# Will this change to a Trainium2 kernel pass its check?

The kernel runs 3 model parts in a row (ditxl, bertb, codegen350) on the 8 cores of one Trainium2 chip. It is written with Tile and Bass and kept as a source tree under src/, which a build step joins into one file. The check builds it, runs it in the instruction-level simulator with the race detector on, and compares the outputs with a reference. The source before the change passes.

## The change

~~~diff
--- a/src/bertb/attn.py
+++ b/src/bertb/attn.py
@@ -34,7 +34,7 @@
     return c.a.bank(3 + half)[0:MY_T, 0 : 6 * (E + 1)].rearrange("p (h e) -> p h e", h=6)
 def mix_pe(c, half):
     if half == 0:
-        c.pe.wait_ge(c.s.bv_in, 48)
+        c.pe.wait_ge(c.s.bv_in, 16)
     c.pe.wait_ge(c.s.bt_ev, 3 * half + 3)
     for s in range(3):
         for i in range(6):
--- a/src/bertb/layer.py
+++ b/src/bertb/layer.py
@@ -2,10 +2,12 @@
 from src.bertb import attn, loads, mlp, proj, qkv
 from src.codegen350 import loads as codegen, prep
 from src.ditxl import mlp as ditxl
-SENDS = 16
+SENDS = 18
 PE = "S0 S1 S2 S3 T0 S4 T1 S5 T2 X0 T3 T4 T5 X1"
 DVE = "S0 S1 S2 T0 S3 T1 S4 T2 S5 T3 X0 T4 T5 X1"
 def run(c):
+    loads.vectors(c)
+    qkv.values_sp(c)
     loads.late(c)
     codegen.run(c)
     qkv.pool(c)
@@ -23,7 +25,6 @@
     prep.keys_pe(c, range(0, 6))
     mlp.columns_pe(c)
     prep.keys_pe(c, range(6, 12))
-    qkv.values(c)
     for m in range(6):
         attn.exp_act(c, m)
     mlp.up_act(c)
--- a/src/bertb/loads.py
+++ b/src/bertb/loads.py
@@ -10,16 +10,16 @@
 def early(c):
     w = {n: c.x[f"bertb_w_{n}"][:, :].rearrange("(k p) c -> p k c", p=128) for n in ("q", "k", "v", "o", "up")}
     c.sp.wait_ge(c.s.q_pe, 10)
+    c.sp.wait_ge(c.s.m_pe, 3)
+    c.sp.wait_ge(c.s.rx_h2c, PER_SEND)
     for i, n in enumerate("qkv"):
         issue(c, AT[n], c.a["bw_qkv"][:, i, :, :], w[n])
     issue(c, AT["o"], c.a["bw_o"][:], w["o"])
-    c.sp.wait_ge(c.s.m_pe, 3)
-    c.sp.wait_ge(c.s.rx_h2, PER_SEND)
     issue(c, AT["up"], c.a["bw_up"][:], w["up"])
-def late(c):
+def vectors(c):
     for n in VECTORS:
         issue(c, AT[n], c.a[n][:], c.x[f"bertb_{KEYS[n]}"][:].partition_broadcast(MY_T))
+def late(c):
     c.sp.wait_ge(c.s.rx_k, PER_SEND)
-    c.sp.wait_ge(c.s.rx_v, PER_SEND)
     issue(c, AT["down"], c.a["bw_down"][:], c.x["bertb_w_down"][:, :].rearrange("(k p) c -> p k c", p=128))
 
--- a/src/bertb/plan.py
+++ b/src/bertb/plan.py
@@ -13,7 +13,7 @@
     ]],
     "act": [[
         ("dy_stays", (128, 1152), BF),
-        ("bxT", (128, KT * MY_T), BF), ("bqT", (128, KT, 64), BF), ("bkT", (128, KT * MY_T), BF), ("bv", (MY_T, D), BF),
+        ("bxT", (128, KT * MY_T), BF), ("bqT", (128, KT, 64), BF), ("bkT", (128, KT * MY_T), BF), ("bv", (MY_T, HEADS, E + 1), BF),
         ("bnmax", (128, 6), F32), ("brinv", (MY_T, HEADS), F32), ("bmixT", (128, KT * MY_T), BF),
         ("bx1", (MY_T, D), F32), ("bt", (MY_T, D), F32), ("bxn", (MY_T, D), BF), ("bx1T", (128, KT * MY_T), BF), ("bhidT", (128, HM * MY_T), BF),
         ("bst", (MY_T, 24), F32), ("bmv", (MY_T, 2), F32), ("brstd", (MY_T, 1), F32),
--- a/src/bertb/qkv.py
+++ b/src/bertb/qkv.py
@@ -3,7 +3,7 @@
 from src.common.arena import BF
 from src.common.blocks import by_tiles, transposes
 from src.common.stream import landed
-from src.bertb.config import CHUNK, COL_K, COL_Q, D, HEADS, KT, MY_T, SCALE
+from src.bertb.config import CHUNK, COL_K, COL_Q, D, E, HEADS, KT, MY_T, SCALE
 from src.bertb.loads import AT
 ALU = mybir.AluOpType
 def columns(c, first, n):
@@ -11,7 +11,7 @@
 def tiles(ap):
     return ap.rearrange("p (m t) -> p m t", t=MY_T)
 def v_all(c):
-    return c.a.dram("bv_dram", (8 * MY_T, D), BF)
+    return c.a.dram("bv_dram", (8 * MY_T, HEADS * (E + 1)), BF)
 def pe(c):
     a, s, pe = c.a, c.s, c.pe
     pe.wait_ge(s.f_dve, 2)
@@ -42,26 +42,26 @@
     for n in (0, 1):
         v.wait_ge(s.bq_pe, 3 + n)
         at = slice(CHUNK * n, CHUNK * n + CHUNK)
-        v.tensor_tensor(a["bv"][:, at], a.bank(3 + n)[0:MY_T, 0:CHUNK], a["bbv"][:, at], ALU.add).then_inc(s.bq_dve, 1)
+        ps, bias = (t.rearrange("p (h e) -> p h e", e=E) for t in (a.bank(3 + n)[0:MY_T, 0:CHUNK], a["bbv"][:, at]))
+        v.tensor_tensor(a["bv"][:, 6 * n : 6 * n + 6, 0:E], ps, bias, ALU.add).then_inc(s.bq_dve, 1)
     v.wait_ge(s.bq_pe, 5)
     v.wait_ge(s.b_pool, 1)
     v.scalar_tensor_tensor(a["bqT"][:, :, 0:MY_T], tiles(a.bank(2)[:, 0 : KT * MY_T]), SCALE, columns(c, COL_Q, KT), op0=ALU.mult, op1=ALU.add).then_inc(s.bq_dve, 1)
 def pool(c):
     a, s, g = c.a, c.s, c.pool
     g.memset(a["bqT"][:], 0.0)
-    g.memset(a["bv_all"][:, :, :, 64:65], 1.0).then_inc(s.b_pool, 1)
+    g.memset(a["bv"][:, :, E : E + 1], 1.0).then_inc(s.b_pool, 1)
     g.wait_ge(s.bq_dve, 2)
     exchange.gather(c, a["bkT_all"][:], a["bkT"][:], s.rx_k)
     g.wait_ge(s.bq_dve, 4)
-    exchange.send(c, v_all(c)[:, :], a["bv"][:], s.rx_v, repeat="R p f -> S (R p) f")
+    exchange.send(c, v_all(c)[:, :], a["bv"][:].rearrange("p h e -> p (h e)"), s.rx_v, repeat="R p f -> S (R p) f")
+    g.wait_ge(s.rx_k, exchange.PER_SEND)
+    g.wait_ge(s.rx_v, exchange.PER_SEND)
 def residual(c):
     a, g, s = c.a, c.pool, c.s
     g.wait_ge(*landed(c, AT["bbo"]))
     g.tensor_tensor(a["bx1"][:], a["dy"][0:MY_T, 0:D], a["bbo"][:], ALU.add).then_inc(s.b_pool, 1)
-def values(c):
-    c.act.wait_ge(c.s.rx_v, exchange.PER_SEND)
-    c.act.wait_ge(c.s.b_pool, 1)
-    for s in range(3):
-        src = v_all(c)[128 * s : 128 * s + 128, :].rearrange("p (h e) -> p h e", h=HEADS)
-        c.act.dma_start(out=c.a["bv_all"][:, s, :, 0:64], in_=src).then_inc(c.s.bv_in, 16)
+def values_sp(c):
+    c.sp.wait_ge(c.s.rx_v, exchange.PER_SEND)
+    c.sp.dma_start(out=c.a["bv_all"][:], in_=v_all(c)[:, :].rearrange("(s p) (h e) -> p s h e", p=128, h=HEADS)).then_inc(c.s.bv_in, 16)
 
--- a/src/codegen350/layer.py
+++ b/src/codegen350/layer.py
@@ -1,5 +1,5 @@
 from src.codegen350 import attn, mlp, prep, qkv
-SENDS = 18
+SENDS = 20
 def run(c):
     qkv.pool(c)
     mlp.pool(c)
--- a/src/ditxl/layer.py
+++ b/src/ditxl/layer.py
@@ -2,7 +2,7 @@
 from src.common.order import steps
 from src.bertb import loads as bertb
 from src.ditxl import attn, gates, ln1, loads, mlp, mod, proj, qkv
-SENDS = 11
+SENDS = 13
 ATTN_PE = "Q0 Q1 S0 S1 Q2 T0 S2 Q3 T1 S3 V0 V1 T2 S4 V2 V3 T3 S5 V4 V5 T4 S6 T5 S7 M X0 T6 S8 T7 S9 T8 S10 T9 S11 T10 T11 X1"
 ATTN_ACT = "Q0 E0 Q2 E1 E2 V0 V1 E3 V2 V3 E4 V4 V5 E5 E6 E7 E8 E9 E10 E11"
 ATTN_DVE = "Q1 S0 S1 T0 S2 Q3 T1 S3 T2 S4 T3 S5 T4 S6 T5 S7 M X0 T6 S8 T7 S9 T8 S10 N T9 S11 T10 T11 X1"
@@ -27,9 +27,9 @@
     gates.pool(c)
     attn.mix_send(c, 1)
     proj.pool_residual(c)
+    mlp.pad(c)
     proj.pool_rstd(c)
     proj.send(c)
-    mlp.pad(c)
     mlp.residual(c)
     mlp.down_send(c)
     c.pool.wait_ge(c.s.tx, SENDS * c.pool.remote_dma_broadcast_local_sem_inc)
--- a/src/ditxl/mlp.py
+++ b/src/ditxl/mlp.py
@@ -9,21 +9,30 @@
     return slice(CHUNK * n, CHUNK * n + CHUNK)
 def up_pe(c):
     h2 = c.a["dh2_all"][:].rearrange("p r (k t) -> p r k t", k=KT)
+    def product(n, k):
+        m, half = divmod(n, 2)
+        w = c.a["dw_up"][:, k, 128 * m : 128 * m + HT[m]]
+        return c.pe.matmul(c.a.bank(n % 8)[0 : HT[m], 0:CHUNK], w, h2[:, 4 * half : 4 * half + 4, k, :], start=k == 0, stop=k == KT - 1)
     c.pe.wait_ge(*landed(c, AT["w_up"]))
-    c.pe.wait_ge(c.s.rx_h2, exchange.PER_SEND)
+    c.pe.wait_ge(c.s.p_dve, 7)
+    c.pe.wait_ge(c.s.p_act, 2)
+    for piece, rx in enumerate((c.s.rx_h2a, c.s.rx_h2b, c.s.rx_h2c)):
+        c.pe.wait_ge(rx, exchange.PER_SEND)
+        if piece < 2:
+            for k in range(3 * piece, 3 * piece + 3):
+                for n in range(8):
+                    product(n, k)
     for n in range(10):
-        m, half = divmod(n, 2)
-        if n >= 4:
-            c.pe.wait_ge(c.s.u_act, n - 3)
-        for k in range(KT):
-            w = c.a["dw_up"][:, k, 128 * m : 128 * m + HT[m]]
-            last = c.pe.matmul(c.a.bank(n % 4)[0 : HT[m], 0:CHUNK], w, h2[:, 4 * half : 4 * half + 4, k, :], start=k == 0, stop=k == KT - 1)
+        if n >= 8:
+            c.pe.wait_ge(c.s.u_act, n - 7)
+        for k in range(6 if n < 8 else 0, KT):
+            last = product(n, k)
         last.then_inc(c.s.u_pe, 1)
 def up_act(c):
     for n in range(10):
         m, half = divmod(n, 2)
         c.act.wait_ge(c.s.u_pe, n + 1)
-        ps = c.a.bank(n % 4)[0 : HT[m], 0:CHUNK].rearrange("p (r c t) -> p r c t", r=4, c=6)
+        ps = c.a.bank(n % 8)[0 : HT[m], 0:CHUNK].rearrange("p (r c t) -> p r c t", r=4, c=6)
         out = c.a["dhidT"][0 : HT[m], m, :].rearrange("p (c r t) -> p r c t", c=6, r=8)[:, 4 * half : 4 * half + 4]
         bias = c.a["cols"][0 : HT[m], COL_UP + m : COL_UP + m + 1]
         c.act.activation(out, ps, AF.Gelu_apprx_tanh, bias=bias).then_inc(c.s.u_act, 1)
--- a/src/ditxl/proj.py
+++ b/src/ditxl/proj.py
@@ -6,6 +6,7 @@
 from src.ditxl.loads import AT
 ALU, AF = mybir.AluOpType, mybir.ActivationFunctionType
 HALVES = (range(0, 5), range(5, KT))
+PIECES = (6, 7, 4)
 def at(n):
     return slice(CHUNK * n, CHUNK * n + CHUNK)
 def tile(k):
@@ -28,12 +29,25 @@
             last = c.pe.matmul(a.bank(1 + n)[0:MY_T, 0:CHUNK], a["dmixT"][:, tile(k)], a["dw_o"][:, k, at(n)], start=k == 0, stop=k == KT - 1)
         last.then_inc(s.p_pe, 1)
     c.pe.wait_ge(s.g_act, 6)
-    for i, ks in enumerate(HALVES):
-        for k in ks:
-            if k % 3 == 0:
-                c.pe.wait_ge(s.p_dve, 3 + k // 3)
-            last = transposes(c.nc, turned(c, 6 + i, ks)[:, tile(k - ks[0])], [a["dxn2"][:, 128 * k : 128 * k + 128]], a["perm"])
+    for n in range(3):
+        c.pe.wait_ge(s.p_dve, 3 + n)
+        ins = [a["dxn2"][:, 128 * k : 128 * k + 128] for k in range(3 * n, 3 * n + 3)]
+        for i, t in enumerate(ins):
+            last = transposes(c.nc, piece_bank(c, n)[:, tile(i)], [t], a["perm"])
         last.then_inc(s.p_pe, 1)
+def piece_bank(c, n):
+    return c.a.bank16(PIECES[n])[:, 0 : 3 * MY_T]
+def piece_out(c, n):
+    a = c.a
+    (c.act if n == 1 else c.dve).wait_ge(c.s.p_pe, 6 + n)
+    for i in range(3):
+        k = 3 * n + i
+        gain, bias = a["dmod"][:, 36 + k : 37 + k], a["dmod"][:, 27 + k : 28 + k]
+        if n == 1:
+            last = c.act.activation(a["dh2T"][:, tile(k)], piece_bank(c, n)[:, tile(i)], AF.Identity, bias=bias, scale=gain)
+        else:
+            last = c.dve.tensor_scalar(a["dh2T"][:, tile(k)], piece_bank(c, n)[:, tile(i)], gain, bias, op0=ALU.mult, op1=ALU.add)
+    last.then_inc(c.s.p_act if n == 1 else c.s.p_dve, 1)
 def pool_residual(c):
     c.pool.wait_ge(c.s.g_act, 3)
     for n in ("bo", "own1", "own0"):
@@ -62,22 +76,16 @@
     v.wait_ge(s.p_pool, 2)
     for n in range(3):
         norms.shift_scale(c.nc, a["dxn2"][:, at(n)], a["dx1"][:, at(n)], mv[:, 0:1], a["drstd"][0:MY_T, 0:1]).then_inc(s.p_dve, 1)
-    v.wait_ge(s.p_pe, 6)
-    for k in HALVES[0]:
-        gain, bias = a["dmod"][:, 36 + k : 37 + k], a["dmod"][:, 27 + k : 28 + k]
-        last = v.tensor_scalar(a["dh2T"][:, tile(k)], turned(c, 6, HALVES[0])[:, tile(k)], gain, bias, op0=ALU.mult, op1=ALU.add)
-    last.then_inc(s.p_dve, 1)
+    piece_out(c, 0)
+    piece_out(c, 2)
 def act(c):
     a, s = c.a, c.s
     c.act.wait_ge(s.p_pe, 2)
     c.act.copy(a["dmixT"][:, 5 * MY_T :], turned(c, 5, HALVES[1])).then_inc(s.p_act, 1)
-    c.act.wait_ge(s.p_pe, 7)
-    for k in HALVES[1]:
-        gain, bias = a["dmod"][:, 36 + k : 37 + k], a["dmod"][:, 27 + k : 28 + k]
-        last = c.act.activation(a["dh2T"][:, tile(k)], turned(c, 7, HALVES[1])[:, tile(k - 5)], AF.Identity, bias=bias, scale=gain)
-    last.then_inc(s.p_act, 1)
+    piece_out(c, 1)
 def send(c):
-    c.pool.wait_ge(c.s.p_dve, 6)
-    c.pool.wait_ge(c.s.p_act, 2)
-    exchange.gather(c, c.a["dh2_all"][:], c.a["dh2T"][:], c.s.rx_h2)
+    for n, (sem, count, rx) in enumerate(((c.s.p_dve, 6, c.s.rx_h2a), (c.s.p_act, 2, c.s.rx_h2b), (c.s.p_dve, 7, c.s.rx_h2c))):
+        c.pool.wait_ge(sem, count)
+        at = slice(3 * MY_T * n, 3 * MY_T * n + 3 * MY_T)
+        exchange.gather(c, c.a["dh2_all"][:, :, at], c.a["dh2T"][:, at], rx)
 
~~~

## Review

The change moves bertb value loads to the sync engine, renames rx_h2 into three semaphores, enlarges the bv tile and spreads ditxl up-projection over eight banks. Where do src/ lines name rx_h2, bv_in, bv_all, rx_v, rx_k, SENDS, dh2_all and u_act?

~~~text
$ grep -rnE 'rx_h2|bv_in|bv_all|rx_v|rx_k|SENDS|dh2_all|bv_dram|turned\(|HALVES|u_act|mlp\.pad|def pad' src
src/ditxl/proj.py:8:HALVES = (range(0, 5), range(5, KT))
src/ditxl/proj.py:13:def turned(c, bank, ks):
src/ditxl/proj.py:20:    for i, ks in enumerate(HALVES):
src/ditxl/proj.py:21:        transposes(c.nc, turned(c, 4 + i, ks), [mix[:, 128 * k : 128 * k + 128] for k in ks], a["id_b"]).then_inc(s.p_pe, 1)
src/ditxl/proj.py:31:    for i, ks in enumerate(HALVES):
src/ditxl/proj.py:35:            last = transposes(c.nc, turned(c, 6 + i, ks)[:, tile(k - ks[0])], [a["dxn2"][:, 128 * k : 128 * k + 128]], a["perm"])
src/ditxl/proj.py:50:    v.tensor_copy(a["dmixT"][:, 0 : 5 * MY_T], turned(c, 4, HALVES[0])).then_inc(s.p_dve, 1)
src/ditxl/proj.py:66:    for k in HALVES[0]:
src/ditxl/proj.py:68:        last = v.tensor_scalar(a["dh2T"][:, tile(k)], turned(c, 6, HALVES[0])[:, tile(k)], gain, bias, op0=ALU.mult, op1=ALU.add)
src/ditxl/proj.py:73:    c.act.copy(a["dmixT"][:, 5 * MY_T :], turned(c, 5, HALVES[1])).then_inc(s.p_act, 1)
src/ditxl/proj.py:75:    for k in HALVES[1]:
src/ditxl/proj.py:77:        last = c.act.activation(a["dh2T"][:, tile(k)], turned(c, 7, HALVES[1])[:, tile(k - 5)], AF.Identity, bias=bias, scale=gain)
src/ditxl/proj.py:82:    exchange.gather(c, c.a["dh2_all"][:], c.a["dh2T"][:], c.s.rx_h2)
src/ditxl/layer.py:5:SENDS = 11
src/ditxl/layer.py:32:    mlp.pad(c)
src/ditxl/layer.py:35:    c.pool.wait_ge(c.s.tx, SENDS * c.pool.remote_dma_broadcast_local_sem_inc)
src/ditxl/layer.py:47:    mod.silu_act(c)
src/ditxl/mlp.py:11:    h2 = c.a["dh2_all"][:].rearrange("p r (k t) -> p r k t", k=KT)
src/ditxl/mlp.py:13:    c.pe.wait_ge(c.s.rx_h2, exchange.PER_SEND)
src/ditxl/mlp.py:17:            c.pe.wait_ge(c.s.u_act, n - 3)
src/ditxl/mlp.py:29:        c.act.activation(out, ps, AF.Gelu_apprx_tanh, bias=bias).then_inc(c.s.u_act, 1)
src/ditxl/mlp.py:33:    c.pe.wait_ge(c.s.u_act, 10)
src/ditxl/mlp.py:59:def pad(c):
src/ditxl/plan.py:11:        [("dh2_all", (128, 8, KT * MY_T), BF), ("dhidT", (128, 5, T), BF), ("dsend", (128, 6, D), BF)],
src/ditxl/mod.py:10:def silu_act(c):
src/bertb/layer.py:5:SENDS = 16
src/bertb/layer.py:17:    c.pool.wait_ge(c.s.tx, SENDS * c.pool.remote_dma_broadcast_local_sem_inc)
src/bertb/mlp.py:27:        c.act.activation(c.a["bhidT"][:, WIDE * i : WIDE * i + WIDE], c.a.bank(3 + i)[:, 0:WIDE], AF.Gelu_apprx_tanh).then_inc(c.s.bu_act, 1)
src/bertb/mlp.py:30:    c.pe.wait_ge(c.s.bu_act, 3)
src/bertb/attn.py:10:        c.pe.wait_ge(c.s.rx_k, exchange.PER_SEND)
src/bertb/attn.py:37:        c.pe.wait_ge(c.s.bv_in, 48)
src/bertb/attn.py:43:            last = c.pe.matmul(mix_bank(c, half)[:, i, :], c.a["bpT"][:, h // 2, at : at + MY_T], c.a["bv_all"][:, s, h, :], start=s == 0 and i == 0, stop=s == 2, skip_group_check=True)
src/bertb/plan.py:11:        ("bkT_all", (128, 8, KT * MY_T), BF), ("bv_all", (128, 3, HEADS, E + 1), BF),
src/bertb/loads.py:17:    c.sp.wait_ge(c.s.rx_h2, PER_SEND)
src/bertb/loads.py:22:    c.sp.wait_ge(c.s.rx_k, PER_SEND)
src/bertb/loads.py:23:    c.sp.wait_ge(c.s.rx_v, PER_SEND)
src/bertb/qkv.py:14:    return c.a.dram("bv_dram", (8 * MY_T, D), BF)
src/bertb/qkv.py:22:    def turned(which, bank):
src/bertb/qkv.py:27:    turned(1, 1)
src/bertb/qkv.py:34:    turned(0, 2)
(53 lines in all)
~~~

Those lines showed rx_h2 waited on in ditxl/mlp.py 13 and bertb/loads.py 17, bv_in in bertb/attn.py 37; 13 of 53 lines were cut off. What order does ditxl/layer.py give each engine, and what stands before and after mlp.pad, proj.send and the bertb early loads?

~~~text
$ cat -n src/ditxl/layer.py | sed -n '1,80p'
1	from src.common import consts
2	from src.common.order import steps
3	from src.bertb import loads as bertb
4	from src.ditxl import attn, gates, ln1, loads, mlp, mod, proj, qkv
5	SENDS = 11
6	ATTN_PE = "Q0 Q1 S0 S1 Q2 T0 S2 Q3 T1 S3 V0 V1 T2 S4 V2 V3 T3 S5 V4 V5 T4 S6 T5 S7 M X0 T6 S8 T7 S9 T8 S10 T9 S11 T10 T11 X1"
7	ATTN_ACT = "Q0 E0 Q2 E1 E2 V0 V1 E3 V2 V3 E4 V4 V5 E5 E6 E7 E8 E9 E10 E11"
8	ATTN_DVE = "Q1 S0 S1 T0 S2 Q3 T1 S3 T2 S4 T3 S5 T4 S6 T5 S7 M X0 T6 S8 T7 S9 T8 S10 N T9 S11 T10 T11 X1"
9	def run(c):
10	    loads.first(c)
11	    bertb.early(c)
12	    pool(c)
13	    pe(c)
14	    act(c)
15	    dve(c)
16	def pool(c):
17	    consts.make(c)
18	    qkv.ones(c)
19	    for n in range(2):
20	        ln1.tile_pool(c, n)
21	    mod.first_send(c)
22	    for n in range(2, 6):
23	        ln1.tile_pool(c, n)
24	    qkv.value_pool(c)
25	    mod.second_send(c)
26	    attn.mix_send(c, 0)
27	    gates.pool(c)
28	    attn.mix_send(c, 1)
29	    proj.pool_residual(c)
30	    proj.pool_rstd(c)
31	    proj.send(c)
32	    mlp.pad(c)
33	    mlp.residual(c)
34	    mlp.down_send(c)
35	    c.pool.wait_ge(c.s.tx, SENDS * c.pool.remote_dma_broadcast_local_sem_inc)
36	def pe(c):
37	    mod.first_pe(c)
38	    mod.pack_pe(c)
39	    ln1.columns_pe(c)
40	    steps(c, ATTN_PE, {"Q": qkv.pair_pe, "V": qkv.value_pe, "S": attn.scores_pe, "T": attn.turn_pe, "M": mod.second_pe, "X": attn.mix_pe})
41	    gates.pe(c, (6, 7))
42	    proj.pe(c)
43	    mlp.up_pe(c)
44	    mlp.down_pe(c)
45	    mlp.sum_pe(c)
46	def act(c):
47	    mod.silu_act(c)
48	    for n in range(6):
49	        ln1.tile_act(c, n)
50	    ln1.columns_out(c, (2, 5, 8), True)
51	    steps(c, ATTN_ACT, {"Q": qkv.pair_out, "V": qkv.value_out, "E": attn.exp_act})
52	    gates.act(c, (6, 7))
53	    proj.act(c)
54	    mlp.up_act(c)
55	    mlp.down_act(c)
56	def dve(c):
57	    mod.silu_dve(c)
58	    for n in range(2):
59	        ln1.tile_dve(c, n)
60	    mod.first_dve(c)
61	    mod.pack_dve(c)
62	    for n in range(2, 6):
63	        ln1.tile_dve(c, n)
64	    mod.total(c, 0, 18, "dmod_all", c.s.rx_mod)
65	    ln1.columns_out(c, (0, 1, 3, 4, 6, 7), False)
66	    table = {"Q": qkv.pair_out, "S": attn.max_dve, "T": attn.turn_dve, "M": mod.second_dve, "X": attn.mix_dve}
67	    table["N"] = lambda c: mod.total(c, 18, 54, "dmod_all2", c.s.rx_mod2)
68	    steps(c, ATTN_DVE, table)
69	    proj.dve(c)
70	    mlp.down_dve(c)
71	    mlp.sum_dve(c)
~~~

The grep showed dh2_all placed in ditxl/plan.py 11 and dh2T written in ditxl/proj.py 68 and 77. In ditxl/proj.py, what counts of p_dve, p_act, p_pe and p_pool does each engine reach, and which banks do the products and the turned tiles use?

~~~text
$ cat -n src/ditxl/proj.py | sed -n '1,80p'
1	from concourse import mybir
2	from src.common import exchange, norms
3	from src.common.blocks import transposes
4	from src.common.stream import landed
5	from src.ditxl.config import CHUNK, EPS, KT, MY_T
6	from src.ditxl.loads import AT
7	ALU, AF = mybir.AluOpType, mybir.ActivationFunctionType
8	HALVES = (range(0, 5), range(5, KT))
9	def at(n):
10	    return slice(CHUNK * n, CHUNK * n + CHUNK)
11	def tile(k):
12	    return slice(MY_T * k, MY_T * k + MY_T)
13	def turned(c, bank, ks):
14	    return c.a.bank16(bank)[:, 0 : MY_T * len(ks)]
15	def pe(c):
16	    a, s = c.a, c.s
17	    mix = a["dmix_all"][:].rearrange("p r f -> p (r f)")
18	    c.pe.wait_ge(s.rx_mix, 2 * exchange.PER_SEND)
19	    c.pe.wait_ge(s.t_ev, 12)
20	    for i, ks in enumerate(HALVES):
21	        transposes(c.nc, turned(c, 4 + i, ks), [mix[:, 128 * k : 128 * k + 128] for k in ks], a["id_b"]).then_inc(s.p_pe, 1)
22	    c.pe.wait_ge(s.s_exp, 12)
23	    c.pe.wait_ge(*landed(c, AT["wo"]))
24	    for n in range(3):
25	        for k in range(KT):
26	            if n == 0 and k in (0, 5):
27	                c.pe.wait_ge(s.p_act if k else s.p_dve, 1)
28	            last = c.pe.matmul(a.bank(1 + n)[0:MY_T, 0:CHUNK], a["dmixT"][:, tile(k)], a["dw_o"][:, k, at(n)], start=k == 0, stop=k == KT - 1)
29	        last.then_inc(s.p_pe, 1)
30	    c.pe.wait_ge(s.g_act, 6)
31	    for i, ks in enumerate(HALVES):
32	        for k in ks:
33	            if k % 3 == 0:
34	                c.pe.wait_ge(s.p_dve, 3 + k // 3)
35	            last = transposes(c.nc, turned(c, 6 + i, ks)[:, tile(k - ks[0])], [a["dxn2"][:, 128 * k : 128 * k + 128]], a["perm"])
36	        last.then_inc(s.p_pe, 1)
37	def pool_residual(c):
38	    c.pool.wait_ge(c.s.g_act, 3)
39	    for n in ("bo", "own1", "own0"):
40	        c.pool.wait_ge(*landed(c, AT[n]))
41	    c.pool.tensor_tensor(c.a["dx1"][:], c.a["dgate2"][:], c.a["dbo"][:], ALU.mult)
42	    c.pool.drain()
43	    c.pool.tensor_tensor(c.a["dx1"][:], c.a["dx1"][:], c.a["dx_own"][:], ALU.add).then_inc(c.s.p_pool, 1)
44	def pool_rstd(c):
45	    c.pool.wait_ge(c.s.p_dve, 2)
46	    norms.rstd(c, c.a["drstd"][0:MY_T, 0:1], c.a["dmv"][0:MY_T, 0, 1:2], EPS).then_inc(c.s.p_pool, 1)
47	def dve(c):
48	    a, s, v = c.a, c.s, c.dve
49	    v.wait_ge(s.p_pe, 1)
50	    v.tensor_copy(a["dmixT"][:, 0 : 5 * MY_T], turned(c, 4, HALVES[0])).then_inc(s.p_dve, 1)
51	    v.wait_ge(s.p_pool, 1)
52	    st, mv = a["dst"][0:MY_T, 0, :], a["dmv"][0:MY_T, 0, :]
53	    for n in range(3):
54	        v.wait_ge(s.p_pe, 3 + n)
55	        v.tensor_tensor(a["dtmp"][:], a.bank(1 + n)[0:MY_T, 0:CHUNK], a["dgate2"][:, at(n)], ALU.mult)
56	        v.drain()
57	        v.tensor_tensor(a["dx1"][:, at(n)], a["dtmp"][:], a["dx1"][:, at(n)], ALU.add)
58	        v.drain()
59	        v.bn_stats(st[:, 6 * n : 6 * n + 6], a["dx1"][:, at(n)])
60	    v.drain()
61	    v.bn_aggr(mv, st).then_inc(s.p_dve, 1)
62	    v.wait_ge(s.p_pool, 2)
63	    for n in range(3):
64	        norms.shift_scale(c.nc, a["dxn2"][:, at(n)], a["dx1"][:, at(n)], mv[:, 0:1], a["drstd"][0:MY_T, 0:1]).then_inc(s.p_dve, 1)
65	    v.wait_ge(s.p_pe, 6)
66	    for k in HALVES[0]:
67	        gain, bias = a["dmod"][:, 36 + k : 37 + k], a["dmod"][:, 27 + k : 28 + k]
68	        last = v.tensor_scalar(a["dh2T"][:, tile(k)], turned(c, 6, HALVES[0])[:, tile(k)], gain, bias, op0=ALU.mult, op1=ALU.add)
69	    last.then_inc(s.p_dve, 1)
70	def act(c):
71	    a, s = c.a, c.s
72	    c.act.wait_ge(s.p_pe, 2)
73	    c.act.copy(a["dmixT"][:, 5 * MY_T :], turned(c, 5, HALVES[1])).then_inc(s.p_act, 1)
74	    c.act.wait_ge(s.p_pe, 7)
75	    for k in HALVES[1]:
76	        gain, bias = a["dmod"][:, 36 + k : 37 + k], a["dmod"][:, 27 + k : 28 + k]
77	        last = c.act.activation(a["dh2T"][:, tile(k)], turned(c, 7, HALVES[1])[:, tile(k - 5)], AF.Identity, bias=bias, scale=gain)
78	    last.then_inc(s.p_act, 1)
79	def send(c):
80	    c.pool.wait_ge(c.s.p_dve, 6)
~~~

The grep showed ditxl/mlp.py 11 to 33 with the up-projection and pad at line 59. What does pad write, on which engine and behind which wait, and which banks do the later products of ditxl/mlp.py use after the up-projection?

~~~text
$ cat -n src/ditxl/mlp.py | sed -n '1,80p'
1	from concourse import mybir
2	from src.common import exchange
3	from src.common.stream import landed
4	from src.ditxl.config import CHUNK, COL_UP, HT, KT, MY_T
5	from src.ditxl.loads import AT
6	ALU, AF = mybir.AluOpType, mybir.ActivationFunctionType
7	DOWN = (4, 5, 6, 7, 0, 1)
8	def at(n):
9	    return slice(CHUNK * n, CHUNK * n + CHUNK)
10	def up_pe(c):
11	    h2 = c.a["dh2_all"][:].rearrange("p r (k t) -> p r k t", k=KT)
12	    c.pe.wait_ge(*landed(c, AT["w_up"]))
13	    c.pe.wait_ge(c.s.rx_h2, exchange.PER_SEND)
14	    for n in range(10):
15	        m, half = divmod(n, 2)
16	        if n >= 4:
17	            c.pe.wait_ge(c.s.u_act, n - 3)
18	        for k in range(KT):
19	            w = c.a["dw_up"][:, k, 128 * m : 128 * m + HT[m]]
20	            last = c.pe.matmul(c.a.bank(n % 4)[0 : HT[m], 0:CHUNK], w, h2[:, 4 * half : 4 * half + 4, k, :], start=k == 0, stop=k == KT - 1)
21	        last.then_inc(c.s.u_pe, 1)
22	def up_act(c):
23	    for n in range(10):
24	        m, half = divmod(n, 2)
25	        c.act.wait_ge(c.s.u_pe, n + 1)
26	        ps = c.a.bank(n % 4)[0 : HT[m], 0:CHUNK].rearrange("p (r c t) -> p r c t", r=4, c=6)
27	        out = c.a["dhidT"][0 : HT[m], m, :].rearrange("p (c r t) -> p r c t", c=6, r=8)[:, 4 * half : 4 * half + 4]
28	        bias = c.a["cols"][0 : HT[m], COL_UP + m : COL_UP + m + 1]
29	        c.act.activation(out, ps, AF.Gelu_apprx_tanh, bias=bias).then_inc(c.s.u_act, 1)
30	def down_pe(c):
31	    c.pe.wait_ge(*landed(c, AT["w_down"]))
32	    c.pe.wait_ge(*landed(c, AT["w_down64"]))
33	    c.pe.wait_ge(c.s.u_act, 10)
34	    c.pe.wait_ge(c.s.d_pool, 2)
35	    for q in range(18):
36	        piece, n = divmod(q, 3)
37	        if q >= 6:
38	            c.pe.wait_ge(*((c.s.d_act, piece - 1) if n == 1 else (c.s.d_dve, 2 * piece - 3 + n // 2)))
39	        for m in range(5):
40	            hid = c.a["dhidT"][:, m, 128 * piece : 128 * piece + 128]
41	            last = c.pe.matmul(c.a.bank(DOWN[q % 6])[:, 0:CHUNK], hid, c.a["dw_down"][:, m, at(n)], start=m == 0, stop=m == 4)
42	        last.then_inc(c.s.d_pe, 1)
43	def down_dve(c):
44	    for q in range(18):
45	        piece, n = divmod(q, 3)
46	        if n != 1:
47	            c.dve.wait_ge(c.s.d_pe, q + 1)
48	            c.dve.tensor_copy(c.a["dsend"][:, piece, at(n)], c.a.bank(DOWN[q % 6])[:, 0:CHUNK]).then_inc(c.s.d_dve, 1)
49	def down_act(c):
50	    for piece in range(6):
51	        q = 3 * piece + 1
52	        c.act.wait_ge(c.s.d_pe, q + 1)
53	        c.act.copy(c.a["dsend"][:, piece, at(1)], c.a.bank(DOWN[q % 6])[:, 0:CHUNK]).then_inc(c.s.d_act, 1)
54	def down_send(c):
55	    for piece in range(6):
56	        c.pool.wait_ge(c.s.d_dve, 2 * piece + 2)
57	        c.pool.wait_ge(c.s.d_act, piece + 1)
58	        exchange.send(c, c.a["drecv"][piece::6, :, :], c.a["dsend"][:, piece, :], c.s.rx_rs, rearrange="R (S p) f -> S p R f")
59	def pad(c):
60	    c.pool.drain()
61	    c.pool.memset(c.a["dw_down"][64:128, 4, :], 0.0).then_inc(c.s.d_pool, 1)
62	    c.pool.wait_ge(c.s.v_pe, 4)
63	    c.pool.memset(c.a["dhidT"][64:128, 4, :], 0.0).then_inc(c.s.d_pool, 1)
64	    c.pool.drain()
65	def residual(c):
66	    c.pool.wait_ge(*landed(c, AT["bd"]))
67	    c.pool.wait_ge(c.s.p_dve, 5)
68	    c.pool.wait_ge(c.s.g_act, 6)
69	    c.pool.tensor_tensor(c.a["dgate2"][:], c.a["dgate5"][:], c.a["dbd"][:], ALU.mult)
70	    c.pool.drain()
71	    c.pool.tensor_tensor(c.a["dx1"][:], c.a["dx1"][:], c.a["dgate2"][:], ALU.add).then_inc(c.s.f_pool, 1)
72	def sum_pe(c):
73	    c.pe.wait_ge(c.s.d_dve, 12)
74	    c.pe.wait_ge(c.s.d_act, 6)
75	    c.pe.wait_ge(c.s.rx_rs, 6 * exchange.PER_SEND)
76	    for n in range(3):
77	        for r in range(8):
78	            last = c.pe.matmul(c.a.bank(2 + n)[0:MY_T, 0:CHUNK], c.a["id_b"][0:MY_T, 0:MY_T], c.a["drecv"][:, r, at(n)], start=r == 0, stop=r == 7)
79	        last.then_inc(c.s.f_pe, 1)
80	def sum_dve(c):
~~~

The diff moves pad before pool_rstd. Those lines showed pad clearing rows 64 to 128 of the last slice of dw_down ahead of its wait for v_pe 4, and the same rows of dhidT behind it; the first grep showed dh2_all as the first tile of its group. Hazards to settle: tenants under dhidT, dh2_all and bank 0, rx_h2c standing in for three pieces, the ones column of bv, SENDS. What shares these bytes in ditxl/plan.py?

~~~text
$ cat -n src/ditxl/plan.py | sed -n '1,60p'
1	from src.common.arena import BF, F32
2	from src.ditxl.config import CHUNK, D, E, HID, KT, MY_E, MY_T, T
3	PLAN = {
4	    "r1": [[("dw_mod", (128, 6 * D), BF), ("dw_mod16", (16, 6 * D), BF)]],
5	    "r2": [[("dx", (128, 6, D), BF), ("dhT", (128, KT, T), BF)]],
6	    "r3": [[("dw_qkv", (128, KT, 3, MY_E), BF)]],
7	    "r4": [[("dw_o", (128, KT, D), BF)], [("drecv", (MY_T, 8, D), BF)]],
8	    "r5": [[("dw_up", (128, KT, HID), BF), ("dw_down", (128, 5, D), BF)], [("dy_all", (MY_T, 8, D), BF)]],
9	    "r6": [
10	        [("dqk", (72, 2, 2, T), BF), ("dv", (128, 6, 2, E + 1), BF), ("dpT", (128, 2, 6, T), BF), ("dp", (128, 4, T), BF)],
11	        [("dh2_all", (128, 8, KT * MY_T), BF), ("dhidT", (128, 5, T), BF), ("dsend", (128, 6, D), BF)],
12	    ],
13	    "kt": [[("dg_rep", (128, 18, MY_T), BF), ("dgap", (128, 576), BF),
14	            ("dgate2", (MY_T, D), F32), ("dgate5", (MY_T, D), F32), ("dx1", (MY_T, D), F32)]],
15	    "act": [[
16	        ("dy", (MY_T, D), BF),
17	        ("dcond", (128, 2), BF), ("dtanh", (128, 2), F32), ("dsilu", (128, 2), BF),
18	        ("dmod_part", (128, 54), F32), ("dmod_all", (128, 8, 18), F32), ("dmod_all2", (128, 8, 36), F32), ("dmod", (128, 54), F32),
19	        ("dst", (128, 6, 18), F32), ("dmv", (128, 6, 2), F32), ("drstd", (128, 6), F32), ("dnb", (128, 6), F32), ("dbq", (72, 2), F32),
20	        ("dnmax", (128, 12), F32), ("drinv", (MY_T, 16), F32), ("dbv", (128, MY_E), BF),
21	        ("dx_own", (MY_T, D), BF), ("dbo", (MY_T, D), BF), ("dbd", (MY_T, D), BF),
22	        ("dxn2", (MY_T, D), BF), ("dmix", (MY_T, 8, MY_E), BF), ("dmix_all", (MY_T, 8, MY_E), BF),
23	        ("dmixT", (128, KT * MY_T), BF), ("dh2T", (128, KT * MY_T), BF),
24	        ("dtmp", (MY_T, CHUNK), F32),
25	    ]],
26	}
~~~

In the printed lines bv and bv_all are tiles of bertb/plan.py and bv grows by one column per head. Where does bertb/plan.py place bv, bv_all, bw_qkv, bw_up and the vectors, and which ditxl regions do they reuse?

~~~text
$ cat -n src/bertb/plan.py | sed -n '1,60p'
1	from src.common.arena import BF, F32
2	from src.bertb.config import D, E, HEADS, HM, KT, MY_T
3	VECTORS = ("bbv", "bbo", "bga", "bba", "bbd", "bgm", "bbm")
4	PLAN = {
5	    "r1": [[("bw_up", (128, KT, HM * 128), BF)]],
6	    "r2": [[("bw_qkv", (128, 3, KT, D), BF)]],
7	    "r3": [[("bw_o", (128, KT, D), BF)]],
8	    "r4": [[("by_all", (MY_T, 8, D), BF), ("bxT3_all", (128, 8, KT * MY_T), BF)]],
9	    "r6": [[("bw_down", (128, HM, D), BF)]],
10	    "kt": [[
11	        ("bkT_all", (128, 8, KT * MY_T), BF), ("bv_all", (128, 3, HEADS, E + 1), BF),
12	        ("bp", (128, 6, 384), BF), ("bpT", (128, 6, 384), BF), ("bmix", (MY_T, D), BF),
13	    ]],
14	    "act": [[
15	        ("dy_stays", (128, 1152), BF),
16	        ("bxT", (128, KT * MY_T), BF), ("bqT", (128, KT, 64), BF), ("bkT", (128, KT * MY_T), BF), ("bv", (MY_T, D), BF),
17	        ("bnmax", (128, 6), F32), ("brinv", (MY_T, HEADS), F32), ("bmixT", (128, KT * MY_T), BF),
18	        ("bx1", (MY_T, D), F32), ("bt", (MY_T, D), F32), ("bxn", (MY_T, D), BF), ("bx1T", (128, KT * MY_T), BF), ("bhidT", (128, HM * MY_T), BF),
19	        ("bst", (MY_T, 24), F32), ("bmv", (MY_T, 2), F32), ("brstd", (MY_T, 1), F32),
20	        *((n, (MY_T, D), BF) for n in VECTORS),
21	        ("by", (MY_T, D), BF), ("bxT3", (128, KT * MY_T), BF),
22	    ]],
23	}
~~~

The counted sends and gathers all pass through common/exchange, whose text has not been printed. Do exchange and arena drain the engine before a send, what does PER_SEND count, and how does the arena place overlapping regions?

~~~text
$ grep -rnE 'def |drain|wait|PER_SEND|broadcast|trigger|return |offset|alloc|\+=|region|max\(|assert|for .* in ' src/common
src/common/arena.py:8:for _name, _bytes in SIZES.items():
src/common/arena.py:10:    _at += _bytes
src/common/arena.py:12:    def __init__(self, nc, plans):
src/common/arena.py:14:        for plan in plans:
src/common/arena.py:15:            for region, tenants in plan.items():
src/common/arena.py:16:                base, size = REGIONS[region]
src/common/arena.py:17:                for tenant in tenants:
src/common/arena.py:19:                    for name, shape, dtype in tenant:
src/common/arena.py:20:                        assert name not in self.where, name
src/common/arena.py:23:                        for d in shape[1:]:
src/common/arena.py:25:                        at += -(-n // 32) * 32
src/common/arena.py:26:                    assert at <= size, (region, [t[0] for t in tenant], at, size)
src/common/arena.py:27:        slab = nc.alloc_sbuf_tensor("arena", [128, sum(SIZES.values()) // 2], BF)
src/common/arena.py:28:        assert nc.sbuf_base <= FIRST + sum(SIZES.values()) + 32, (nc.sbuf_base, slab)
src/common/arena.py:29:        self.psum = nc.alloc_psum_tensor("psum", [128, 8 * BANK], F32)
src/common/arena.py:30:    def __getitem__(self, name):
src/common/arena.py:32:            offset, shape, dtype = self.where[name]
src/common/arena.py:33:            self.made[name] = self.nc.alloc_sbuf_tensor_at(name, list(shape), dtype, offset=offset)
src/common/arena.py:35:        return self.made[name]
src/common/arena.py:36:    def dram(self, name, shape, dtype):
src/common/arena.py:40:        return self.made[name]
src/common/arena.py:41:    def bank(self, i, n=1):
src/common/arena.py:42:        return self.psum[:, i * BANK : (i + n) * BANK]
src/common/arena.py:43:    def bank16(self, i, n=1):
src/common/arena.py:44:        return self.bank(i, n).bitcast(BF)
src/common/stream.py:1:def landed(c, i):
src/common/stream.py:2:    return c.ring[i % len(c.ring)], 16 * (i // len(c.ring) + 1)
src/common/stream.py:3:def issue(c, i, out, src):
src/common/stream.py:6:        c.sp.wait_ge(c.ring[i % r], 16 * (i // r))
src/common/order.py:2:def steps(c, order, table):
src/common/order.py:3:    for step in order.split():
src/common/order.py:7:def section(c, name, late=()):
src/common/order.py:12:        for n, engine in (("pe", c.pe), ("act", c.act), ("dve", c.dve), ("pool", c.pool)):
src/common/order.py:13:            engine.drain().then_inc(getattr(c.s, f"end_{name}_{n}"), 1)
src/common/order.py:14:        late = {n: (sem, count) for sem, count, n in late}
src/common/order.py:15:        used = [t[:] for n, t in c.a.used.items() if n not in late] + [c.a.psum[:]]
src/common/order.py:16:        for n in ("pe", "act", "dve", "pool"):
src/common/order.py:18:        for n, key in late.items():
src/common/order.py:21:    def __init__(self, tc):
src/common/order.py:23:    def __getattr__(self, name):
(91 lines in all)
~~~

The plan lines place dh2_all and dhidT over dqk, dv and dpT, and bv_all over dgate2; exchange itself was cut off. Open: whether vectors may overwrite dh2T while its first two pieces are read, and the ones column of bv. What do gather, send and PER_SEND do in the exchange file?

~~~text
$ grep -rnE . src/common/exchange.py
1:PER_SEND = 16
2:def send(c, out, src, rx, **how):
3:    return c.pool.remote_dma_broadcast_einops(out, src, rx, c.s.tx, **how)
4:def gather(c, out, src, rx):
5:    return send(c, out, src, rx, repeat="R p f -> S p R f")
6:def all_to_all(c, out, src, rx):
7:    return send(c, out, src, rx, rearrange="R p S f -> S p R f")
8:WORLD = [list(range(8))]
9:def tile_broadcast(tc, out, src, **how):
10:    with tc.collective(replica_groups=WORLD, shared_outs=[out], sems=1) as cc:
11:        inc = cc.remote_dma_broadcast_einops(out, src, remote_sem=cc.sems[0], **how)
12:        cc.wait_inc(cc.sems[0], inc, acquire=[out])
13:def tile_gather(tc, out, src):
14:    tile_broadcast(tc, out, src, repeat="R p f -> S p R f")
15:def tile_all_to_all(tc, out, src):
16:    tile_broadcast(tc, out, src, rearrange="R p S f -> S p R f")
~~~

The earlier lines of common/order.py named a section with late tiles, engine drains and semaphores made by attribute; the cut list did not show how they are tied together. What does section order across layers, does it hold the sync engine, and how many semaphores can it make?

~~~text
$ cat -n src/common/order.py | sed -n '1,60p'
1	from contextlib import contextmanager
2	def steps(c, order, table):
3	    for step in order.split():
4	        f = table[step[0]]
5	        f(c, int(step[1:])) if step[1:] else f(c)
6	@contextmanager
7	def section(c, name, late=()):
8	    done = {}
9	    c.a.used.clear()
10	    with c.tc.tile_critical(name=name, done=done):
11	        yield
12	        for n, engine in (("pe", c.pe), ("act", c.act), ("dve", c.dve), ("pool", c.pool)):
13	            engine.drain().then_inc(getattr(c.s, f"end_{name}_{n}"), 1)
14	        late = {n: (sem, count) for sem, count, n in late}
15	        used = [t[:] for n, t in c.a.used.items() if n not in late] + [c.a.psum[:]]
16	        for n in ("pe", "act", "dve", "pool"):
17	            done[getattr(c.s, f"end_{name}_{n}"), 1] = used
18	        for n, key in late.items():
19	            done[key] = [c.a[n][:]]
20	class Sems:
21	    def __init__(self, tc):
22	        self.__dict__["tc"] = tc
23	    def __getattr__(self, name):
24	        self.__dict__[name] = self.tc.alloc_semaphore(f"k_{name}", fresh=name.startswith("rx"))
25	        return self.__dict__[name]
26	class Ctx:
27	    def __init__(self, tc, arena, ins):
28	        self.tc, self.nc, self.a, self.x = tc, tc.nc, arena, ins
29	        self.pe, self.act, self.dve, self.pool, self.sp = tc.nc.tensor, tc.nc.scalar, tc.nc.vector, tc.nc.gpsimd, tc.nc.sync
30	        self.s = Sems(tc)
31	        self.ring = [getattr(self.s, f"load{i}") for i in range(24)]
~~~

Section ends drain pe, act, dve and pool, exchange.send adds no drain, and names starting with rx get fresh semaphores; no limit was shown. The ones column of bv is now a Pool memset read by a Pool-triggered send. What do the pages of docs say on drain, and on engine writes before a DMA from the same engine?

~~~text
$ grep -rnE 'drain|remote_dma_broadcast|(same|issuing|triggering) engine|in program order|posted' docs
(library or docs, not printed)
~~~

The DVE side of bertb/qkv.py is still unread. In which order do bertb lines wait on b_pool and raise bq_dve, and which lines of src/ touch v_pe, m_pe, tx and the sections?

~~~text
$ grep -rnE 'b_pool|bq_dve|v_pe|m_pe|s\.tx\b|section\(|landed\(c, AT\["bbv|(g|pool)\.drain|late=|q_pe, 10' src
src/ditxl/proj.py:42:    c.pool.drain()
src/ditxl/layer.py:35:    c.pool.wait_ge(c.s.tx, SENDS * c.pool.remote_dma_broadcast_local_sem_inc)
src/ditxl/layer.py:45:    mlp.sum_pe(c)
src/ditxl/mlp.py:60:    c.pool.drain()
src/ditxl/mlp.py:62:    c.pool.wait_ge(c.s.v_pe, 4)
src/ditxl/mlp.py:64:    c.pool.drain()
src/ditxl/mlp.py:70:    c.pool.drain()
src/ditxl/mlp.py:72:def sum_pe(c):
src/ditxl/attn.py:55:        last.then_inc(c.s.v_pe, 1)
src/ditxl/attn.py:58:        c.dve.wait_ge(c.s.v_pe, 2 * h + half + 1)
src/ditxl/mod.py:30:    last.then_inc(c.s.m_pe, 1)
src/ditxl/mod.py:40:    transposes(c.nc, c.a.bank16(1)[:, 0:152], [c.a["rows"][:], c.a["rows2"][:]], c.a["id_b"]).then_inc(c.s.m_pe, 1)
src/ditxl/mod.py:42:    c.dve.wait_ge(c.s.m_pe, 1)
src/ditxl/mod.py:49:    c.dve.wait_ge(c.s.m_pe, 2)
src/ditxl/mod.py:69:    c.dve.wait_ge(c.s.m_pe, 3)
src/ditxl/ln1.py:19:    c.pool.drain()
src/schedule.py:15:    with section(c, "ditxl"):
src/schedule.py:17:    with section(c, "bertb", late=[(c.s.rx_y, PER_SEND, "dy_all"), (c.s.rx_y1, PER_SEND, "by_all")]):
src/schedule.py:22:    with section(c, "codegen350"):
src/common/order.py:7:def section(c, name, late=()):
src/common/consts.py:20:    g.drain()
src/common/consts.py:24:    g.drain()
src/common/consts.py:30:    g.drain()
src/common/exchange.py:3:    return c.pool.remote_dma_broadcast_einops(out, src, rx, c.s.tx, **how)
src/common/norms.py:11:    c.pool.drain()
src/bertb/proj.py:44:    v.wait_ge(s.b_pool, 2)
src/bertb/proj.py:46:    v.wait_ge(s.b_pool, 3)
src/bertb/proj.py:57:    norms.rstd(c, a["brstd"][:], a["bmv"][:, 1:2], EPS).then_inc(s.b_pool, 1)
src/bertb/proj.py:62:    g.drain()
src/bertb/proj.py:65:        g.drain()
src/bertb/proj.py:67:    last.then_inc(s.b_pool, 1)
src/bertb/layer.py:17:    c.pool.wait_ge(c.s.tx, SENDS * c.pool.remote_dma_broadcast_local_sem_inc)
src/bertb/mlp.py:40:    v.wait_ge(s.b_pool, 4)
src/bertb/mlp.py:46:    v.wait_ge(s.b_pool, 5)
src/bertb/mlp.py:51:    v.wait_ge(s.b_pool, 6)
src/bertb/mlp.py:58:    norms.rstd(c, a["brstd"][:], a["bmv"][:, 1:2], EPS).then_inc(s.b_pool, 1)
src/bertb/mlp.py:60:    norms.rstd(c, a["brstd"][:], a["bmv"][:, 1:2], EPS).then_inc(s.b_pool, 1)
src/bertb/attn.py:9:        c.pe.wait_ge(c.s.bq_dve, 5)
src/bertb/attn.py:44:    last.then_inc(c.s.bm_pe, 1)
src/bertb/attn.py:46:    c.dve.wait_ge(c.s.bm_pe, half + 1)
(65 lines in all)
~~~

Those lines put q at bq_dve 5 and v_pe at one per mix half; whether b_pool guards bq_dve 4 in bertb/qkv.py was cut off. docs/trainium-docs/engines/02-vector-engine.md line 349 calls a pair of Vector instructions exposed when neither a wait on the first, nor a drain, nor a held instruction follows it, up to and including the second. Does that rule order the bv memset before the send that follows two waits?

~~~text
$ cat -n docs/trainium-docs/engines/02-vector-engine.md | sed -n '322,400p'
(library or docs, not printed)
~~~

The page leaves it to raw code to place the semaphore for a read after a write on one engine, a hazard it measured on Vector and Scalar instructions in the default relaxed ordering mode; its held rule concerns Vector instructions, and a wait is not counted as an instruction in it. It does not show how a Pool-triggered DMA is treated. Left open: the detector's rule for that send, own reads of dh2T behind rx_h2c, and the size of act. Does the check report the unguarded bv memset?

## Verdict

1. The change splits the dh2T gather into three, uses eight banks, moves pad, and sends bv with its ones column.
2. pad: v_pe rises once per mix half (ditxl/attn.py 55), so v_pe 4 follows the mixes before dhidT is cleared over dpT. This point is closed.
3. up_pe: p_dve 7 and p_act 2 follow the DVE and ACT readers printed in proj.py; n 8 and 9 wait for u_act 1 and 2. Attention readers of bank 0 were not opened; likely safe.
4. Counts: each piece has its own rx semaphore; SENDS rises by 2 in all three layers of the diff, matching two extra gathers.
5. bertb vectors follow rx_h2c on the sync engine. By the plan, bga and bba likely overlie dh2T; whether rx_h2c covers the reads of the first two pieces is open.
6. bv grows from 1536 to 1560 bytes, 32 more after rounding; the act size was not read, so memory is open.
7. Weightiest: qkv.pool sets bv's ones column to 1.0 with a Pool memset and raises b_pool. The send waits for bq_dve 4, but in the diff DVE waits for b_pool after both value additions, before q (bq_dve 5, attn.py 9). exchange.send has no drain. Before, the ones lay in bv_all, guarded by b_pool. Now no printed wait or drain orders memset and DMA read, so a data race is likely.

Forecast: data race.

## The check

~~~text
tile_stack_ditxl_bertb_codegen350.py: 37 modules, 1584 lines
E   concourse.bass_interp.WorkerRaceCondition: Worker process crashed during simulation: 1 (exit code 1), 2 (exit code 1), 3 (exit code 1), 4 (exit code 1), 5 (exit code 1), 6 (exit code 1), 7 (exit code 1), 8 (exit code 1)
E   Worker 1 raised bass_rust.RaceCondition: Single-core race (core 0)
E   READ(timed_kernel/bv_1683) without proper synchronization with prior op WRITE(timed_kernel/bv_1683) which is Pool instruction #75, but this READ is only synchronized with Pool instructions through #73.
E   Prior Instruction I-1684 :  PL Memset out=[dt.bfloat16@timed_kernel/bv_1683_set+64:[[780, 48], [65, 12]]] mode=Const constant=16256  update:S[k_b_pool]++1 layer=timed_kernel
E   Current Instruction I-1690 :  PL RemoteDMABroadcastHostgenTriggerAnt wait:S[k_bq_dve]>=4 out=[dt.bfloat16@bv_dram_set:[[1, 1], [1, 299520]]] in=[dt.bfloat16@timed_kernel/bv_1683_set:[[780, 48], [1, 780]]] contiguous_bytes=1560 remote_sem=176 remote_sem_name=k_rx_v local_sem_update=SyncUpdate(sync_type='semaphore', id=134, ant_name='k_tx', update_mode='sem-add-imm', update_value=16, update_reg=None) src_stride_d=0 src_stride_i=262144 src_stride_j=0 dst_stride_s=74880 dst_stride_i=1560 dst_stride_j=0 dim_i=48 dim_j=1 dst_shared=False cce=0 cce_dtype=0 replica_group_size=8 port_peer_only=False  layer=timed_kernel
E   Prior WRITE AP: PhysicalAccessPattern(ap=[[780, 48], [65, 12]], offset=64, dtype=dt.bfloat16, dynamic_ap_info=None, memref='timed_kernel/bv_1683', memsetref='timed_kernel/bv_1683_set', shape_register=None, bass_ap=None)
E   Current READ AP: PhysicalAccessPattern(ap=[[780, 48], [1, 780]], offset=0, dtype=dt.bfloat16, dynamic_ap_info=None, memref='timed_kernel/bv_1683', memsetref='timed_kernel/bv_1683_set', shape_register=None, bass_ap=None)
E   Shadow view of prior WRITE:1343
E   Shadow view of current READ:1381
E   Prior Instruction Traceback:
E     File "test_sim_stack_ditxl_bertb_codegen350.py", line 1161, in test_tile_stack_ditxl_bertb_codegen350
E       _rtest()
E     File "test_sim_stack_ditxl_bertb_codegen350.py", line 867, in test_tile_stack_ditxl_bertb_codegen350
E       _ret = tile_stack_ditxl_bertb_codegen350_kernel(tc, ins, outs)
E     File "src/main.py:7, in tile_stack_ditxl_bertb_codegen350_kernel
E       schedule__program(tc, ins, outs)
E     File "src/schedule.py:18, in schedule__program
E       bertb_layer__run(c)
E     File "src/bertb/layer.py:13, in bertb_layer__run
E       bertb_qkv__pool(c)
E     File "src/bertb/qkv.py:53, in bertb_qkv__pool
E       g.memset(a["bv"][:, :, bertb_config__E : bertb_config__E + 1], 1.0).then_inc(s.b_pool, 1)
E   Current Instruction Traceback:
E     File "test_sim_stack_ditxl_bertb_codegen350.py", line 1161, in test_tile_stack_ditxl_bertb_codegen350
E       _rtest()
E     File "test_sim_stack_ditxl_bertb_codegen350.py", line 867, in test_tile_stack_ditxl_bertb_codegen350
E       _ret = tile_stack_ditxl_bertb_codegen350_kernel(tc, ins, outs)
E     File "src/main.py:7, in tile_stack_ditxl_bertb_codegen350_kernel
E       schedule__program(tc, ins, outs)
E     File "src/schedule.py:18, in schedule__program
E       bertb_layer__run(c)
E     File "src/bertb/layer.py:13, in bertb_layer__run
E       bertb_qkv__pool(c)
E     File "src/bertb/qkv.py:57, in bertb_qkv__pool
E       common_exchange__send(c, bertb_qkv__v_all(c)[:, :], a["bv"][:].rearrange("p h e -> p (h e)"), s.rx_v, repeat="R p f -> S (R p) f")
E     File "src/common/exchange.py:3, in common_exchange__send
E       return c.pool.remote_dma_broadcast_einops(out, src, rx, c.s.tx, **how)
E     File "concourse/bass.py", line 830, in remote_dma_broadcast_einops
E   caused by RuntimeError: in instruction I-1690: OpDebugInfo(OpDebugInfoData { op_name: None, tensorizer_id: None, filename: Some("tile_stack_ditxl_bertb_codegen350.py"), lineno: Some(153), bass_funcname: Some("common_exchange__send"), kernel_name: Some("test_tile_stack_ditxl_bertb_codegen350:timed_kernel"), 
E   (The other workers' errors are in this exception's `raised`, and on stderr.)
1 failed
~~~

## Finding the cause

The check reports the race: the send I-1690 reads bv after the Pool memset I-1684, synchronized with Pool instructions only through #73. What do the dve and pool functions of src/bertb/qkv.py show about b_pool, bq_dve and the exact lines between the memset and the send?

~~~text
$ cat -n src/bertb/qkv.py | sed -n '14,70p'
14	    return c.a.dram("bv_dram", (8 * MY_T, HEADS * (E + 1)), BF)
15	def pe(c):
16	    a, s, pe = c.a, c.s, c.pe
17	    pe.wait_ge(s.f_dve, 2)
18	    x = a["dy"][0:MY_T, 0:D]
19	    transposes(c.nc, a.bank16(0)[:, 0 : KT * MY_T], [x[:, 128 * k : 128 * k + 128] for k in range(KT)], a["id_b"]).then_inc(s.bq_pe, 1)
20	    xT = [a["bxT"][:, MY_T * k : MY_T * k + MY_T] for k in range(KT)]
21	    w = a["bw_qkv"]
22	    def turned(which, bank):
23	        outs = [a.bank(bank)[:, MY_T * m : MY_T * m + MY_T] for m in range(KT)]
24	        by_tiles(c.nc, outs, lambda m, k: w[:, which, k, 128 * m : 128 * m + 128], lambda m, k: xT[k], KT).then_inc(s.bq_pe, 1)
25	    pe.wait_ge(*landed(c, AT["k"]))
26	    pe.wait_ge(s.bq_dve, 1)
27	    turned(1, 1)
28	    pe.wait_ge(*landed(c, AT["v"]))
29	    for n in (0, 1):
30	        for k in range(KT):
31	            last = pe.matmul(a.bank(3 + n)[0:MY_T, 0:CHUNK], xT[k], w[:, 2, k, CHUNK * n : CHUNK * n + CHUNK], start=k == 0, stop=k == KT - 1)
32	        last.then_inc(s.bq_pe, 1)
33	    pe.wait_ge(*landed(c, AT["q"]))
34	    turned(0, 2)
35	def dve(c):
36	    a, s, v = c.a, c.s, c.dve
37	    v.wait_ge(s.bq_pe, 1)
38	    v.tensor_copy(a["bxT"][:], a.bank16(0)[:, 0 : KT * MY_T]).then_inc(s.bq_dve, 1)
39	    v.wait_ge(s.bq_pe, 2)
40	    v.tensor_tensor(tiles(a["bkT"][:]), tiles(a.bank(1)[:, 0 : KT * MY_T]), columns(c, COL_K, KT), ALU.add).then_inc(s.bq_dve, 1)
41	    v.wait_ge(*landed(c, AT["bbv"]))
42	    for n in (0, 1):
43	        v.wait_ge(s.bq_pe, 3 + n)
44	        at = slice(CHUNK * n, CHUNK * n + CHUNK)
45	        ps, bias = (t.rearrange("p (h e) -> p h e", e=E) for t in (a.bank(3 + n)[0:MY_T, 0:CHUNK], a["bbv"][:, at]))
46	        v.tensor_tensor(a["bv"][:, 6 * n : 6 * n + 6, 0:E], ps, bias, ALU.add).then_inc(s.bq_dve, 1)
47	    v.wait_ge(s.bq_pe, 5)
48	    v.wait_ge(s.b_pool, 1)
49	    v.scalar_tensor_tensor(a["bqT"][:, :, 0:MY_T], tiles(a.bank(2)[:, 0 : KT * MY_T]), SCALE, columns(c, COL_Q, KT), op0=ALU.mult, op1=ALU.add).then_inc(s.bq_dve, 1)
50	def pool(c):
51	    a, s, g = c.a, c.s, c.pool
52	    g.memset(a["bqT"][:], 0.0)
53	    g.memset(a["bv"][:, :, E : E + 1], 1.0).then_inc(s.b_pool, 1)
54	    g.wait_ge(s.bq_dve, 2)
55	    exchange.gather(c, a["bkT_all"][:], a["bkT"][:], s.rx_k)
56	    g.wait_ge(s.bq_dve, 4)
57	    exchange.send(c, v_all(c)[:, :], a["bv"][:].rearrange("p h e -> p (h e)"), s.rx_v, repeat="R p f -> S (R p) f")
58	    g.wait_ge(s.rx_k, exchange.PER_SEND)
59	    g.wait_ge(s.rx_v, exchange.PER_SEND)
60	def residual(c):
61	    a, g, s = c.a, c.pool, c.s
62	    g.wait_ge(*landed(c, AT["bbo"]))
63	    g.tensor_tensor(a["bx1"][:], a["dy"][0:MY_T, 0:D], a["bbo"][:], ALU.add).then_inc(s.b_pool, 1)
64	def values_sp(c):
65	    c.sp.wait_ge(c.s.rx_v, exchange.PER_SEND)
66	    c.sp.dma_start(out=c.a["bv_all"][:], in_=v_all(c)[:, :].rearrange("(s p) (h e) -> p s h e", p=128, h=HEADS)).then_inc(c.s.bv_in, 16)
~~~

The race output names k_b_pool as the semaphore that the memset raises; the earlier list was cut before qkv.py. Which lines of src/bertb wait on b_pool or raise it, so that a Pool wait at 1 is met by the memset and nothing else?

~~~text
$ grep -rnE b_pool src
src/bertb/proj.py:44:    v.wait_ge(s.b_pool, 2)
src/bertb/proj.py:46:    v.wait_ge(s.b_pool, 3)
src/bertb/proj.py:57:    norms.rstd(c, a["brstd"][:], a["bmv"][:, 1:2], EPS).then_inc(s.b_pool, 1)
src/bertb/proj.py:67:    last.then_inc(s.b_pool, 1)
src/bertb/mlp.py:40:    v.wait_ge(s.b_pool, 4)
src/bertb/mlp.py:46:    v.wait_ge(s.b_pool, 5)
src/bertb/mlp.py:51:    v.wait_ge(s.b_pool, 6)
src/bertb/mlp.py:58:    norms.rstd(c, a["brstd"][:], a["bmv"][:, 1:2], EPS).then_inc(s.b_pool, 1)
src/bertb/mlp.py:60:    norms.rstd(c, a["brstd"][:], a["bmv"][:, 1:2], EPS).then_inc(s.b_pool, 1)
src/bertb/qkv.py:48:    v.wait_ge(s.b_pool, 1)
src/bertb/qkv.py:53:    g.memset(a["bv"][:, :, E : E + 1], 1.0).then_inc(s.b_pool, 1)
src/bertb/qkv.py:63:    g.tensor_tensor(a["bx1"][:], a["dy"][0:MY_T, 0:D], a["bbo"][:], ALU.add).then_inc(s.b_pool, 1)
~~~

The traceback runs through src/bertb/layer.py line 13, whose order has been seen in the diff but not in full. Which Pool functions of the bertb layer follow qkv.pool, so that no b_pool increment stands ahead of the memset?

~~~text
$ cat -n src/bertb/layer.py | sed -n '1,50p'
1	from src.common.order import steps
2	from src.bertb import attn, loads, mlp, proj, qkv
3	from src.codegen350 import loads as codegen, prep
4	from src.ditxl import mlp as ditxl
5	SENDS = 18
6	PE = "S0 S1 S2 S3 T0 S4 T1 S5 T2 X0 T3 T4 T5 X1"
7	DVE = "S0 S1 S2 T0 S3 T1 S4 T2 S5 T3 X0 T4 T5 X1"
8	def run(c):
9	    loads.vectors(c)
10	    qkv.values_sp(c)
11	    loads.late(c)
12	    codegen.run(c)
13	    qkv.pool(c)
14	    ditxl.y_send(c)
15	    qkv.residual(c)
16	    proj.pool(c)
17	    prep.turn(c)
18	    mlp.pool(c)
19	    c.pool.wait_ge(c.s.tx, SENDS * c.pool.remote_dma_broadcast_local_sem_inc)
20	    qkv.pe(c)
21	    steps(c, PE, {"S": attn.scores_pe, "T": attn.turn_pe, "X": attn.mix_pe})
22	    proj.pe(c)
23	    mlp.up_pe(c)
24	    mlp.down_pe(c)
25	    prep.keys_pe(c, range(0, 6))
26	    mlp.columns_pe(c)
27	    prep.keys_pe(c, range(6, 12))
28	    for m in range(6):
29	        attn.exp_act(c, m)
30	    mlp.up_act(c)
31	    prep.keys_out(c, (0, 1, 2, 3, 4, 5, 6, 8, 10))
32	    qkv.dve(c)
33	    steps(c, DVE, {"S": attn.max_dve, "T": attn.turn_dve, "X": attn.mix_dve})
34	    proj.dve(c)
35	    mlp.up_dve(c)
36	    mlp.dve(c)
37	    prep.keys_out(c, prep.ON_DVE)
~~~

Lines 52 to 57 of qkv.py show the memset raising b_pool, the send waiting for bq_dve 4 alone, and DVE waiting for b_pool 1 at line 48, after both value additions. In bertb/layer.py residual follows qkv.pool, so the other increments come later on Pool. Does a Pool wait for b_pool 1 before the send cure the race?

The detector names the Pool memset I-1684 (qkv.py line 53), which writes column 64 of each head of bv, and the send I-1690 (line 57), which reads all 780 columns. The send waits for bq_dve 4, and that count comes from lines 38, 40 and 46 (two additions) of the same file. DVE waits for b_pool 1 at line 48, after those additions, so bq_dve 4 carries no news of the memset. In this run the place of the memset ahead of the send on Pool did not order the two: the read was synchronized through Pool instruction #73, the memset is #75. The change set this off by moving the ones column from bv_all, which the send did not read, into bv, without a wait.

~~~diff
--- a/src/bertb/qkv.py
+++ b/src/bertb/qkv.py
@@ -53,6 +53,7 @@
     g.memset(a["bv"][:, :, E : E + 1], 1.0).then_inc(s.b_pool, 1)
     g.wait_ge(s.bq_dve, 2)
     exchange.gather(c, a["bkT_all"][:], a["bkT"][:], s.rx_k)
+    g.wait_ge(s.b_pool, 1)
     g.wait_ge(s.bq_dve, 4)
     exchange.send(c, v_all(c)[:, :], a["bv"][:].rearrange("p h e -> p (h e)"), s.rx_v, repeat="R p f -> S (R p) f")
     g.wait_ge(s.rx_k, exchange.PER_SEND)
~~~

The race on bv should vanish, since the memset raises b_pool to 1 on completion and the send now stands behind that count. The wait cannot block, as the memset is ahead on Pool. The check likely passes; the own reads of dh2T behind rx_h2c remain the main doubt.

~~~text
tile_stack_ditxl_bertb_codegen350.py: 37 modules, 1585 lines
Relative error of output 0 in the simulator: 2.482e-03
Relative error of output 1 in the simulator: 4.501e-03
Relative error of output 2 in the simulator: 6.046e-03
1 passed
~~~

## Why

In src/bertb/qkv.py the change moved the ones column from bv_all into bv, so the send of bv (line 57) also reads what the Pool memset at line 53 writes. That send waited for bq_dve 4, a count made by DVE at lines 38, 40 and 46; DVE waits for b_pool 1 at line 48, after those increments. The check reported a RaceCondition between memset I-1684 and send I-1690, both on Pool: the read was synchronized only through Pool instruction #73, while the memset is #75. With one Pool wait for b_pool 1 added ahead of the send, and nothing else changed, the check passed.

In these runs, the send of bv held when the counts awaited before it covered each write of the bytes it read, and failed when bq_dve 4 left out the memset.

Read before the verdict: src/ditxl/layer.py:1-80, src/ditxl/proj.py:1-80, src/ditxl/mlp.py:1-80, src/ditxl/plan.py:1-60, src/bertb/plan.py:1-60, src/common/order.py:1-60, docs/trainium-docs/engines/02-vector-engine.md:322-400.
